# Will this change to a Trainium2 kernel pass its check?

The kernel runs 3 model parts in a row (whispd, granmoe, helium) on the 8 cores of one Trainium2 chip. It is written with Tile and Bass and kept as a source tree under src/, which a build step joins into one file. The check builds it, runs it in the instruction-level simulator with the race detector on, and compares the outputs with a reference. The source before the change passes.

## The change

~~~diff
--- a/src/common/stream.py
+++ b/src/common/stream.py
@@ -1,17 +1,21 @@
-RING = 8
+RING, TRICKLE = 8, 2
 class Load:
-    def __init__(self, name, dst, src, after=()):
-        self.name, self.dst, self.src, self.after = name, dst, src, after
+    def __init__(self, name, dst, src, after=(), trickle=False):
+        self.name, self.dst, self.src, self.after, self.trickle = name, dst, src, after, trickle
 def slot(k, i):
     return k.sem(f"stream.{i % RING}")
-def issue(k, loads, first):
-    for i, load in enumerate(loads, first):
+def complete(k, engine, i):
+    engine.wait_ge(slot(k, i), 16 * (i // RING + 1))
+def issue(k, loads):
+    for i, load in enumerate(loads):
         for name, count in load.after:
             k.sp.wait_ge(k.sem(name), count)
-        if i >= RING:
-            k.sp.wait_ge(slot(k, i), 16 * (i // RING))
+        ahead = i - (TRICKLE if load.trickle else RING)
+        if ahead >= 0:
+            complete(k, k.sp, ahead)
+        if load.trickle and i >= RING:
+            complete(k, k.sp, i - RING)
         k.sp.dma_start(out=load.dst, in_=load.src).then_inc(slot(k, i), 16)
 def need(k, engine, index, name):
-    i = index[name]
-    engine.wait_ge(slot(k, i), 16 * (i // RING + 1))
+    complete(k, engine, index[name])
 
--- a/src/granmoe/experts.py
+++ b/src/granmoe/experts.py
@@ -6,22 +6,24 @@
 from src.common.transpose import turn
 from src.granmoe import tokens
 from src.granmoe.config import EXPERTS
-BLOCK = (0, 0, 2, 2, 2, 2, 6, 6)
+from src.granmoe.loads import TRICKLE
+def block(e, matrix, slot):
+    return slot // 2 * 2 if (e, matrix) in TRICKLE else (0, 0, 2, 2, 2, 2, 6, 6)[slot]
 def products(k, e, slots, index):
     t, ring, order = k.t, e % 2, tokens.ORDER
-    begun = {BLOCK[slot] for slot in order[: order.index(slots[0])]}
+    seen = {(w, block(e, w, slot)) for w in ("wg", "wu") for slot in order[: order.index(slots[0])]}
     for slot in slots:
         if e == 0:
             tokens.ready(k, k.pe, slot)
         for w, bank, done, used in (("wg", 4, "moe.g", "moe.silu"), ("wu", 6, "moe.u", "moe.hid")):
             if slot == order[0] and e >= 2:
                 wait(k, k.pe, (used, e - 1))
-            if BLOCK[slot] not in begun:
-                need(k, k.pe, index, f"{w}{e}.{BLOCK[slot]}")
+            if (w, block(e, w, slot)) not in seen:
+                need(k, k.pe, index, f"{w}{e}.{block(e, w, slot)}")
+                seen.add((w, block(e, w, slot)))
             last = k.pe.matmul(k.ps[bank + ring][:, :], lhsT=t.h_m[:, slot, :], rhs=getattr(t, f"{w}{e}")[:, slot, :], start=slot == order[0], stop=slot == order[-1], skip_group_check=True)
             if slot == order[-1]:
                 last.then_inc(k.sem(done), 1)
-        begun.add(BLOCK[slot])
 def hidden(k, e):
     t, ring = k.t, e % 2
     wait(k, k.act, ("moe.g", e + 1), ("moe.hid", max(e - 1, 0)), ("moe.rs", 2))
--- a/src/granmoe/loads.py
+++ b/src/granmoe/loads.py
@@ -4,18 +4,18 @@
     gain = k.ins["granmoe_g_m"]
     rows = [(k.t.moe_gain_in[:, s : s + n], gain[f : f + 128 * n].rearrange("(p c) -> p c", c=n)) for s, f, n in BLOCKS]
     return rows + [(k.t.gates[:], k.ins["granmoe_gates"][:, :])]
-GATES = {
-    (2, "wu"): [("heads2", 32), ("heads2.left", 32)],
-    (3, "wu"): [("y0", 48)],
-}
+GATES = {(2, "wu"): [("heads2", 32), ("heads2.left", 32)]}
+TRICKLE = ((2, "wg"), (3, "wg"), (3, "wu"))
 def weights(k):
     out = []
     for e in range(EXPERTS):
         for short, name in (("wg", "gate"), ("wu", "up")):
-            src, dst = k.ins["granmoe_w_" + name], getattr(k.t, f"{short}{e}")
+            src, dst, trickle = k.ins["granmoe_w_" + name], getattr(k.t, f"{short}{e}"), (e, short) in TRICKLE
             for s, f, n in BLOCKS:
-                after = GATES.get((e, short), ()) if s == 0 else ()
-                out.append(Load(f"{short}{e}.{s}", dst[:, s : s + n, :], src[e, f : f + 128 * n, :].rearrange("(p c) n -> p c n", c=n), after))
-        out.append(Load(f"wd{e}", getattr(k.t, f"wd{e}")[:], k.ins["granmoe_w_down"][e].rearrange("(p c) n -> p c n", c=4), GATES.get((e, "wd"), ())))
-    return out
+                rows, step = src[e, f : f + 128 * n, :].rearrange("(p c) n -> p c n", c=n), 2 if trickle else n
+                for c in range(0, n, step):
+                    after = GATES.get((e, short), ()) if s + c == 0 else ()
+                    out.append(Load(f"{short}{e}.{s + c}", dst[:, s + c : s + c + step, :], rows[:, c : c + step, :], after, trickle))
+        out.append(Load(f"wd{e}", getattr(k.t, f"wd{e}")[:], k.ins["granmoe_w_down"][e].rearrange("(p c) n -> p c n", c=4)))
+    return out[:-1], out[-1:]
 
--- a/src/main.py
+++ b/src/main.py
@@ -15,11 +15,11 @@
     slab, banks = arena.slab(nc)
     with slab, banks as psum:
         k = Context(tc, ins, psum, shared.PLACES + whispd_plan.PLACES + granmoe_plan.PLACES + helium_plan.PLACES)
-        with tc.tile_critical(name="stack"):
+        with tc.tile_critical(name="stack", no_gpsimd_drain=True):
             schedule.emit(k)
         y0, y1, y2 = outs
-        nc.sync.dma_start(out=y0[0:128, :], in_=k.t.y0[:])
-        nc.sync.dma_start(out=y0[128:192, :], in_=k.t.y0_rest[:])
+        nc.sync.dma_start(out=y2[:, :], in_=k.t.y2[:].rearrange("b r c -> b (r c)"))
+        nc.scalar.dma_start(out=y0[0:128, :], in_=k.t.y0[:])
         nc.sync.dma_start(out=y1[:, :], in_=k.t.y1[:])
-        nc.sync.dma_start(out=y2[:, :], in_=k.t.y2[:].rearrange("b r c -> b (r c)"))
+        nc.scalar.dma_start(out=y0[128:192, :], in_=k.t.y0_rest[:])
 
--- a/src/schedule.py
+++ b/src/schedule.py
@@ -1,4 +1,5 @@
 from src.common import consts, exchange, stream, tables, vectors, warm
+from src.common.order import wait
 from src.granmoe import combine, experts
 from src.granmoe import loads as granmoe_loads
 from src.granmoe import tokens as granmoe_tokens
@@ -8,8 +9,8 @@
 from src.helium import tokens as helium_tokens
 from src.whispd import biases, cross_attn, cross_kv, cross_q, handover, loads, mlp, norms, out_proj, qkv, self_attn
 def emit(k):
-    experts_weights, (projections, rest) = granmoe_loads.weights(k), helium_loads.weights(k)
-    every = loads.weights(k) + experts_weights[:-1] + projections + experts_weights[-1:] + rest
+    (experts_weights, last_down), (projections, rest) = granmoe_loads.weights(k), helium_loads.weights(k)
+    every = loads.weights(k) + experts_weights + projections + last_down + rest
     index = {load.name: i for i, load in enumerate(every)}
     enter(k, every)
     whispd(k, index)
@@ -18,14 +19,12 @@
     settle(k)
 def enter(k, every):
     vectors.fetch(k, k.sp, "kv", loads.group(k, "kv"))
-    vectors.fetch(k, k.act, "qkv", loads.group(k, "qkv"))
-    vectors.fetch(k, k.act, "gain", loads.group(k, "gain"))
-    stream.issue(k, every, 0)
+    stream.issue(k, every)
     tables.logs(k)
     k.locate()
     consts.emit(k)
     exchange.meet(k)
-    for name in ("cross", "mlp"):
+    for name in ("gain", "qkv", "cross", "mlp"):
         vectors.fetch(k, k.pool, name, loads.group(k, name))
     vectors.fetch(k, k.pool, "granmoe", granmoe_loads.vectors(k))
     vectors.fetch(k, k.pool, "helium", helium_loads.vectors(k))
@@ -33,9 +32,10 @@
     t = k.t
     k.pe.wait_ge(k.sem("consts.pool"), 1)
     warm.spin(k, 40)
-    norms.enter(k, index)
-    biases.emit(k)
-    qkv.seed(k)
+    wait(k, k.pe, ("vec.kv", 32), ("consts.dve", 2))
+    norms.statistics(k, index)
+    biases.emit(k, 0)
+    norms.enter(k)
     cross_kv.turned(k, 0, index)
     cross_kv.lifted(k, 0)
     for i in range(cross_kv.OWN):
@@ -46,6 +46,10 @@
         cross_kv.copies(k, i)
         if i == 0:
             norms.turn_in(k)
+        if i == 3:
+            wait(k, k.pe, ("vec.qkv", 48), ("ln_a.hi", 3))
+            qkv.seed(k)
+            biases.emit(k, 1)
         if i in (3, 5):
             cross_kv.piece(k, i // 4)
     qkv.emit(k, index)
@@ -62,7 +66,7 @@
     norms.other_gains(k)
     cross_q.seed(k)
     warm.spin(k, 24)
-    out_proj.project(k, "heads", index, "wo", t.mix_all)
+    out_proj.project(k, "heads", index, "wo", 2, t.mix_all)
     norms.before_cross(k, meanwhile=lambda: warm.spin(k, 30))
     cross_q.emit(k, index)
     out_proj.seed_bias(k)
@@ -72,7 +76,7 @@
     mlp.seed(k)
     warm.spin(k, 30, bank=3)
     consts.emit_folds(k)
-    out_proj.project(k, "heads2", index, "wco", t.mix_all2)
+    out_proj.project(k, "heads2", index, "wco", 6, t.mix_all2)
     norms.before_mlp(k, meanwhile=lambda: warm.spin(k, 30, bank=3))
     tables.gelu(k)
     mlp.up(k, index)
--- a/src/whispd/biases.py
+++ b/src/whispd/biases.py
@@ -2,23 +2,17 @@
 from src.common.matmul import row
 from src.common.order import wait
 from src.whispd.config import B_CK, B_CV, B_K, B_V, E
-def emit(k):
-    t, ps, ones = k.t, k.ps, k.t.ones
-    wait(k, k.pe, ("vec.kv", 32), ("vec.qkv", 48), ("consts.dve", 2))
-    for n, first in enumerate((B_CK, B_K)):
-        for h in range(3):
-            at = E if h == 1 else 0
-            last = row(k.pe, ps[6][at : at + E, 3 * n + h : 3 * n + h + 1], t.rows[0:1, first + h * E : first + h * E + E], ones[0:1, 0:1], opens=n == 0 and h < 2)
-    last.then_inc(k.sem("bias.pe"), 1)
-    for n, first in enumerate((B_CV, B_V)):
-        last = row(k.pe, ps[5][:, 192 * n : 192 * n + 192], ones[0:1, 0:128], t.rows[0:1, first : first + 192], opens=n == 0)
-    last.then_inc(k.sem("bias.pe"), 1)
-    wait(k, k.dve, ("bias.pe", 1))
-    by_column = ps[6][:, 0:6].rearrange("p (n h) -> p n h", n=2)
-    k.dve.tensor_copy(out=t.k_bias[0:E, :, 0:3:2], in_=by_column[0:E, :, 0:3:2]).then_inc(k.sem("bias.dve"), 1)
-    k.dve.tensor_copy(out=t.k_bias[E : 2 * E, :, 1], in_=by_column[E : 2 * E, :, 1]).then_inc(k.sem("bias.dve"), 1)
-    wait(k, k.dve, ("bias.pe", 2))
-    k.dve.tensor_copy(out=t.v_bias[:], in_=ps[5][:, 0:384].rearrange("p (n c) -> p n c", n=2)).then_inc(k.sem("bias.dve"), 1)
+def emit(k, n):
+    t, bank, ones = k.t, k.ps[(5, 3)[n]], k.t.ones
+    first_k, first_v = ((B_CK, B_CV), (B_K, B_V))[n]
+    for h in range(3):
+        at = E if h == 1 else 0
+        row(k.pe, bank[at : at + E, 192 + h : 193 + h], t.rows[0:1, first_k + h * E : first_k + h * E + E], ones[0:1, 0:1], opens=h < 2)
+    row(k.pe, bank[:, 0:192], ones[0:1, 0:128], t.rows[0:1, first_v : first_v + 192], opens=True).then_inc(k.sem("bias.pe"), 1)
+    wait(k, k.dve, ("bias.pe", n + 1))
+    k.dve.tensor_copy(out=t.k_bias[0:E, n, 0:3:2], in_=bank[0:E, 192:195:2]).then_inc(k.sem("bias.dve"), 1)
+    k.dve.tensor_copy(out=t.k_bias[E : 2 * E, n, 1:2], in_=bank[E : 2 * E, 193:194]).then_inc(k.sem("bias.dve"), 1)
+    k.dve.tensor_copy(out=t.v_bias[:, n, :], in_=bank[:, 0:192]).then_inc(k.sem("bias.dve"), 1)
 def keys_out(k, out, bank, n, width, sem):
     t, dve = k.t, k.dve
     both = bank[0:E, 0 : 2 * width].rearrange("e (h r) -> e h r", h=2)
--- a/src/whispd/loads.py
+++ b/src/whispd/loads.py
@@ -17,9 +17,9 @@
 }
 def group(k, name):
     return [vector(k, v) for v in GROUPS[name]]
-def _rows(k, dst, name, pieces=1, after=()):
+def _rows(k, dst, name, pieces=1, after=(), trickle=False):
     w, src, n = getattr(k.t, dst), k.ins["whispd_" + name].rearrange("(p c) n -> p c n", c=6), 6 // pieces
-    return [Load(f"{dst}.{i}", w[:, n * i : n * i + n, :], src[:, n * i : n * i + n, :], after if i == 0 else ()) for i in range(pieces)]
+    return [Load(f"{dst}.{i}", w[:, n * i : n * i + n, :], src[:, n * i : n * i + n, :], after if i == 0 else (), trickle) for i in range(pieces)]
 def weights(k):
     mem = k.ins["whispd_mem"].rearrange("(i p) d -> p i d", p=128)
     down = k.ins["whispd_w_down"].rearrange("(m p) n -> p m n", p=128)
@@ -36,8 +36,8 @@
         *_rows(k, "wv", "w_v"),
         *_rows(k, "wo", "w_o", 2),
         *_rows(k, "wcq", "w_cq"),
-        *_rows(k, "wco", "w_co", 2),
-        *_rows(k, "wup", "w_up", 2),
+        *_rows(k, "wco", "w_co", 6, trickle=True),
+        *_rows(k, "wup", "w_up", 6, trickle=True),
         *[Load(f"wdown.{i}", k.t.wdown[:, 3 * i : 3 * i + 3, :], down[:, 3 * i : 3 * i + 3, :], heads if i == 0 else ()) for i in range(2)],
     ]
 
--- a/src/whispd/mlp.py
+++ b/src/whispd/mlp.py
@@ -16,7 +16,7 @@
     return k.ps[4 + m // 3][:, m % 3 * 96 : m % 3 * 96 + 96]
 def up(k, index):
     t = k.t
-    for i in range(2):
+    for i in (4, 5):
         need(k, k.pe, index, f"wup.{i}")
     for m in range(6):
         for c in ORDER:
--- a/src/whispd/norms.py
+++ b/src/whispd/norms.py
@@ -5,12 +5,14 @@
 from src.whispd.out_proj import residual
 def _of(k, first):
     return k.t.gains[:, first : first + 6]
-def enter(k, index):
+def _tiles(k):
+    return [[(k.t.x[:, i, lo : lo + 384], lo, []) for lo in (0, 384)] for i in range(2)]
+def statistics(k, index):
+    need(k, k.dve, index, "x")
+    prenorm.statistics(k, "ln_a", _tiles(k))
+def enter(k):
     t = k.t
-    need(k, k.dve, index, "x")
-    tiles = [[(t.x[:, i, lo : lo + 384], lo, []) for lo in (0, 384)] for i in range(2)]
-    prenorm.statistics(k, "ln_a", tiles)
-    prenorm.normalize(k, "ln_a", tiles)
+    prenorm.normalize(k, "ln_a", _tiles(k))
     k.dve.wait_ge(k.sem("vec.gain"), 32)
     k.dve.tensor_copy(out=t.gains[:, 0:12], in_=t.gains_in[:, 0:12]).then_inc(k.sem("gains.dve"), 1)
     k.dve.wait_ge(k.sem("gains.dve"), 1)
--- a/src/whispd/out_proj.py
+++ b/src/whispd/out_proj.py
@@ -20,10 +20,10 @@
 def gather(k, name, src, out, after):
     wait(k, k.pool, after)
     exchange.within_half(k, name, lambda g, member: (out[32 * g : 32 * g + 32].rearrange("p j q -> p (j q)"), src[:]))
-def project(k, name, index, weights, mixed):
+def project(k, name, index, weights, pieces, mixed):
     w = getattr(k.t, weights)
-    for i in range(2):
-        need(k, k.pe, index, f"{weights}.{i}")
+    need(k, k.pe, index, f"{weights}.{pieces - 2}")
+    need(k, k.pe, index, f"{weights}.{pieces - 1}")
     exchange.landed(k, k.pe, name, 32)
     for bank, lo, hi in HALVES:
         chain(k.pe, k.ps[bank][0:ROWS, 0 : hi - lo], [(mixed[:, j, :], w[:, j, lo:hi]) for j in range(6)]).then_inc(k.sem(name + ".pe"), 1)
--- a/src/whispd/qkv.py
+++ b/src/whispd/qkv.py
@@ -20,6 +20,7 @@
             last = chain(pe, out, [(getattr(t, name)[:, c, cols], t.h_t[:, c, :]) for c in range(6)], opens=bank == 2 and i == 0)
         last.then_inc(done, 1)
     need(k, pe, index, "wv.0")
+    wait(k, pe, ("bias.dve", 6))
     for j in range(2):
         last = chain(pe, ps[3][0:ROWS, j * 192 : j * 192 + 192], [(t.h_t[:, c, j * 96 : j * 96 + 96], t.wv[:, c, :]) for c in range(6)], opens=j == 0)
     last.then_inc(done, 1)
@@ -31,7 +32,7 @@
     both = ps[4][0:E, 0:384].rearrange("e (h q) -> e h q", h=2)
     k.act.copy(out=t.queries[0:E, 0:3:2, :], in_=both[:, :, mine]).then_inc(act, 1)
     k.act.copy(out=t.queries[0:E, 1, :], in_=ps[4][E : 2 * E, mine]).then_inc(act, 1)
-    k.dve.wait_ge(k.sem("qkv.pe"), 2)
+    wait(k, k.dve, ("qkv.pe", 2), ("bias.dve", 6))
     biases.keys_out(k, t.keys[0:E], ps[2], 1, 192, dve)
     k.dve.wait_ge(k.sem("qkv.pe"), 3)
     by_head = lambda ap, j: ap.rearrange("r (j h e) -> r j h e", j=j, h=3)
~~~

## Review

The diff rewrites stream.issue, drops the y0 gate on expert 3's wu load and reorders biases and norms in schedule.py. Starting from the schedule.py hunk: in what order do the stages stand before the change, and what waits on consts and vec groups are there among them?

~~~text
$ cat -n src/schedule.py | sed -n '1,80p'
1	from src.common import consts, exchange, stream, tables, vectors, warm
2	from src.granmoe import combine, experts
3	from src.granmoe import loads as granmoe_loads
4	from src.granmoe import tokens as granmoe_tokens
5	from src.helium import attend, cache, fold, output
6	from src.helium import loads as helium_loads
7	from src.helium import qkv as helium_qkv
8	from src.helium import tokens as helium_tokens
9	from src.whispd import biases, cross_attn, cross_kv, cross_q, handover, loads, mlp, norms, out_proj, qkv, self_attn
10	def emit(k):
11	    experts_weights, (projections, rest) = granmoe_loads.weights(k), helium_loads.weights(k)
12	    every = loads.weights(k) + experts_weights[:-1] + projections + experts_weights[-1:] + rest
13	    index = {load.name: i for i, load in enumerate(every)}
14	    enter(k, every)
15	    whispd(k, index)
16	    granmoe(k, index)
17	    helium(k, index)
18	    settle(k)
19	def enter(k, every):
20	    vectors.fetch(k, k.sp, "kv", loads.group(k, "kv"))
21	    vectors.fetch(k, k.act, "qkv", loads.group(k, "qkv"))
22	    vectors.fetch(k, k.act, "gain", loads.group(k, "gain"))
23	    stream.issue(k, every, 0)
24	    tables.logs(k)
25	    k.locate()
26	    consts.emit(k)
27	    exchange.meet(k)
28	    for name in ("cross", "mlp"):
29	        vectors.fetch(k, k.pool, name, loads.group(k, name))
30	    vectors.fetch(k, k.pool, "granmoe", granmoe_loads.vectors(k))
31	    vectors.fetch(k, k.pool, "helium", helium_loads.vectors(k))
32	def whispd(k, index):
33	    t = k.t
34	    k.pe.wait_ge(k.sem("consts.pool"), 1)
35	    warm.spin(k, 40)
36	    norms.enter(k, index)
37	    biases.emit(k)
38	    qkv.seed(k)
39	    cross_kv.turned(k, 0, index)
40	    cross_kv.lifted(k, 0)
41	    for i in range(cross_kv.OWN):
42	        if i + 1 < cross_kv.OWN:
43	            cross_kv.turned(k, i + 1, index)
44	            cross_kv.lifted(k, i + 1)
45	        cross_kv.products(k, i, index)
46	        cross_kv.copies(k, i)
47	        if i == 0:
48	            norms.turn_in(k)
49	        if i in (3, 5):
50	            cross_kv.piece(k, i // 4)
51	    qkv.emit(k, index)
52	    self_attn.scores(k)
53	    warm.spin(k, 6)
54	    self_attn.maxima(k)
55	    self_attn.shift(k)
56	    warm.spin(k, 8)
57	    self_attn.mix(k)
58	    warm.spin(k, 8)
59	    self_attn.turned(k)
60	    out_proj.gather(k, "heads", t.mix_t, t.mix_all, ("self.dve", 5))
61	    out_proj.seed_x(k, index)
62	    norms.other_gains(k)
63	    cross_q.seed(k)
64	    warm.spin(k, 24)
65	    out_proj.project(k, "heads", index, "wo", t.mix_all)
66	    norms.before_cross(k, meanwhile=lambda: warm.spin(k, 30))
67	    cross_q.emit(k, index)
68	    out_proj.seed_bias(k)
69	    cross_attn.emit(k)
70	    cross_attn.finish(k)
71	    out_proj.gather(k, "heads2", t.mix_t2, t.mix_all2, ("cross.mix_t", 1))
72	    mlp.seed(k)
73	    warm.spin(k, 30, bank=3)
74	    consts.emit_folds(k)
75	    out_proj.project(k, "heads2", index, "wco", t.mix_all2)
76	    norms.before_mlp(k, meanwhile=lambda: warm.spin(k, 30, bank=3))
77	    tables.gelu(k)
78	    mlp.up(k, index)
79	    mlp.quarter(k)
80	    tables.logs(k)
~~~

schedule.py lines 36 to 38 place norms.enter before biases.emit and qkv.seed; the lines do not show who sets the consts and vec counts. From the diff's waits on vec.kv, vec.qkv, consts.dve, ln_a.hi and bias.dve: which lines set or wait on these, and which use t.ones, k_bias, v_bias and t.rows?

~~~text
$ grep -rnE 'consts\.(dve|pool|act)|"vec\.|bias\.(dve|pe)|k_bias|v_bias|t\.rows|\bones\b|ln_a|gains\.dve' src
src/schedule.py:34:    k.pe.wait_ge(k.sem("consts.pool"), 1)
src/common/consts.py:6:    p, d = k.sem("consts.pool"), k.sem("consts.dve")
src/common/consts.py:14:    dve.memset(t.ones[:], 1.0).then_inc(d, 1)
src/common/consts.py:17:    wait(k, pool, ("consts.dve", 1))
src/common/consts.py:19:        wait(k, pool, ("consts.pool", step))
src/common/consts.py:23:        wait(k, pool, ("consts.pool", step))
src/common/consts.py:26:    t, dve, d = k.t, k.dve, k.sem("consts.dve")
src/common/plan.py:5:    ("ones", [1, 192], BF16),
src/common/vectors.py:3:        engine.dma_start(out=out, in_=src).then_inc(k.sem(f"vec.{group}"), 16)
src/common/matmul.py:6:def row(pe, out, ones, bias, opens=False):
src/common/matmul.py:7:    return chain(pe, out, [(ones, bias)], opens)
src/whispd/cross_q.py:8:    wait(k, k.pe, ("vec.cross", 64), ("self.dve", 5))
src/whispd/cross_q.py:10:        row(k.pe, out, k.t.rows[0:1, B_CQ + cols.start : B_CQ + cols.stop], k.t.ones[0:1, 0:96], opens=i == 0)
src/whispd/cross_kv.py:26:        wait(k, k.pe, ("bias.dve", 3))
src/whispd/cross_kv.py:36:    k.dve.tensor_tensor(out=t.values_c[:, i, :, 0:E], in0=by_head(ps[:, 256:448]), in1=by_head(t.v_bias[:, 0, :]), op=ADD).then_inc(out, 1)
src/whispd/handover.py:22:    wait(k, k.pe, ("consts.dve", 7))
src/whispd/mlp.py:12:        row(k.pe, _hidden(k, m), t.rows[0:1, B_UP + 128 * m : B_UP + 128 * m + 128], t.ones[0:1, 0:96], opens=m % 3 == 0)
src/whispd/mlp.py:14:        row(k.pe, k.ps[6 + bank][0:ROWS, 0 : hi - lo], t.quarter[0:1, 0:96], t.rows[0:1, B_DOWN + lo : B_DOWN + hi], opens=True)
src/whispd/biases.py:6:    t, ps, ones = k.t, k.ps, k.t.ones
src/whispd/biases.py:7:    wait(k, k.pe, ("vec.kv", 32), ("vec.qkv", 48), ("consts.dve", 2))
src/whispd/biases.py:11:            last = row(k.pe, ps[6][at : at + E, 3 * n + h : 3 * n + h + 1], t.rows[0:1, first + h * E : first + h * E + E], ones[0:1, 0:1], opens=n == 0 and h < 2)
src/whispd/biases.py:12:    last.then_inc(k.sem("bias.pe"), 1)
src/whispd/biases.py:14:        last = row(k.pe, ps[5][:, 192 * n : 192 * n + 192], ones[0:1, 0:128], t.rows[0:1, first : first + 192], opens=n == 0)
src/whispd/biases.py:15:    last.then_inc(k.sem("bias.pe"), 1)
src/whispd/biases.py:16:    wait(k, k.dve, ("bias.pe", 1))
src/whispd/biases.py:18:    k.dve.tensor_copy(out=t.k_bias[0:E, :, 0:3:2], in_=by_column[0:E, :, 0:3:2]).then_inc(k.sem("bias.dve"), 1)
src/whispd/biases.py:19:    k.dve.tensor_copy(out=t.k_bias[E : 2 * E, :, 1], in_=by_column[E : 2 * E, :, 1]).then_inc(k.sem("bias.dve"), 1)
src/whispd/biases.py:20:    wait(k, k.dve, ("bias.pe", 2))
src/whispd/biases.py:21:    k.dve.tensor_copy(out=t.v_bias[:], in_=ps[5][:, 0:384].rearrange("p (n c) -> p n c", n=2)).then_inc(k.sem("bias.dve"), 1)
src/whispd/biases.py:25:    wide = t.k_bias[0:E, n, 0:3:2].rearrange("e (h o) -> e h o", o=1).broadcast_to([E, 2, width])
src/whispd/biases.py:27:    dve.tensor_scalar(out=out[:, 1, :], in0=bank[E : 2 * E, 0:width], scalar1=t.k_bias[E : 2 * E, n, 1:2], scalar2=None, op0=ADD).then_inc(sem, 1)
src/whispd/plan.py:21:    ("k_bias", [128, 2, 3], F32),
src/whispd/plan.py:22:    ("v_bias", [128, 2, 192], BF16),
src/whispd/self_attn.py:11:    wait(k, pe, ("consts.pool", 5), ("qkv.act", 2), ("qkv.dve", 2))
src/whispd/self_attn.py:49:    wait(k, pe, ("consts.dve", 3))
src/whispd/out_proj.py:10:    wait(k, k.pe, ("vec.cross", 64))
src/whispd/out_proj.py:15:        row(k.pe, out, k.t.ones[0:1, 0:96], k.t.rows[0:1, B_O + lo : B_O + hi])
src/whispd/out_proj.py:17:    wait(k, k.pe, ("vec.mlp", 80), ("ln_c.dve", 5), ("ln_c.act", 3))
src/whispd/out_proj.py:19:        row(k.pe, k.ps[bank][0:ROWS, 0 : hi - lo], k.t.ones[0:1, 0:96], k.t.rows[0:1, B_CO + lo : B_CO + hi])
src/whispd/loads.py:10:    return k.t.rows[0:1, ROWS[name] : ROWS[name] + src.shape[0]], as_row(src[:])
(58 lines in all)
~~~

The printed lines name cross_kv.py:26 as a reader of bias.dve 3 and biases.py:7 to 21 as the old single pass; the output stopped at 40 of 58 lines. The new biases.emit(k, 0) fills bank 5 and biases.emit(k, 1) bank 3 inside the loop. From cross_kv.py:26: which banks do turned, lifted, products and piece use, and what do they wait on?

~~~text
$ cat -n src/whispd/cross_kv.py | sed -n '1,70p'
1	from src.common import exchange
2	from src.common.kinds import ADD
3	from src.common.matmul import chain
4	from src.common.order import wait
5	from src.common.stream import need
6	from src.common.transpose import turn
7	from src.whispd import biases
8	from src.whispd.config import E, HEADS
9	from src.whispd.qkv import pair_and_third
10	OWN = 6
11	PIECES = ((0, 4), (4, 6))
12	def turned(k, i, index):
13	    t = k.t
14	    need(k, k.pe, index, f"mem.{(0, 1, 1, 3, 3, 3)[i]}")
15	    wait(k, k.pe, ("kv.mem_t", i))
16	    turn(k.pe, [(k.pb[7][:, c * 128 : c * 128 + 128], t.mem[:, i, c:768:6]) for c in range(6)], t.ident).then_inc(k.sem("kv.turned"), 1)
17	def lifted(k, i):
18	    t = k.t
19	    wait(k, k.act, ("kv.turned", i + 1), ("kv.pe", max(i - 1, 0)))
20	    k.act.copy(out=t.mem_t[:, i % 2], in_=k.pb[7][:, 0:768].rearrange("p (c r) -> p c r", c=6)).then_inc(k.sem("kv.mem_t"), 1)
21	def products(k, i, index):
22	    t, ps, mem_t = k.t, k.ps[5 + i % 2], k.t.mem_t[:, i % 2]
23	    if i == 0:
24	        need(k, k.pe, index, "wck.0")
25	        need(k, k.pe, index, "wcv.0")
26	        wait(k, k.pe, ("bias.dve", 3))
27	    wait(k, k.pe, ("kv.out", max(3 * i - 3, 0)), ("kv.mem_t", i + 1))
28	    for n, (out, cols) in enumerate(pair_and_third(ps, 128)):
29	        chain(k.pe, out, [(t.wck[:, c, cols], mem_t[:, c, :]) for c in range(6)], opens=n == 0)
30	    chain(k.pe, ps[:, 256:448], [(mem_t[:, c, :], t.wcv[:, c, :]) for c in range(6)]).then_inc(k.sem("kv.pe"), 1)
31	def copies(k, i):
32	    t, ps, out = k.t, k.ps[5 + i % 2], k.sem("kv.out")
33	    wait(k, k.dve, ("kv.pe", i + 1))
34	    biases.keys_out(k, t.keys_c[0:E, i], ps, 0, 128, out)
35	    by_head = lambda ap: ap.rearrange("r (h e) -> r h e", h=HEADS)
36	    k.dve.tensor_tensor(out=t.values_c[:, i, :, 0:E], in0=by_head(ps[:, 256:448]), in1=by_head(t.v_bias[:, 0, :]), op=ADD).then_inc(out, 1)
37	def piece(k, n):
38	    t, (lo, hi) = k.t, PIECES[n]
39	    wait(k, k.pool, ("kv.out", 3 * hi))
40	    flat = lambda ap: ap.rearrange("p i h e -> p (i h e)")
41	    exchange.across_halves(k, f"kv.in{n}", [
42	        (flat(t.keys_c[0:E, OWN + lo : OWN + hi]), flat(t.keys_c[0:E, lo:hi])),
43	        (flat(t.values_c[:, OWN + lo : OWN + hi]), flat(t.values_c[:, lo:hi])),
44	    ])
~~~

The grep put uses of consts.pool and consts.dve at consts.py lines 6 to 26; the diff moves the gain and qkv fetches to the Pool queue, and has the first bias pass wait for vec.kv 32 and consts.dve 2, the second also for vec.qkv 48. From consts.py:14 and 17: what do consts.emit and its helpers write, in which engine order, and who counts what?

~~~text
$ cat -n src/common/consts.py | sed -n '1,45p'
1	from src.common.kinds import ADD, FREE, GE, NE
2	from src.common.order import wait
3	HIDDEN = -float(2**100)
4	def emit(k):
5	    t, pool, dve = k.t, k.pool, k.dve
6	    p, d = k.sem("consts.pool"), k.sem("consts.dve")
7	    dve.memset(t.ident[:], 0.0)
8	    dve.memset(t.mask[:, 0:192], 0.0)
9	    dve.memset(t.mask[:, 192:288], HIDDEN)
10	    dve.memset(t.mask_t[:, 0:2, :], 0.0)
11	    dve.memset(t.mask_t[:, 2, :], HIDDEN).then_inc(d, 1)
12	    dve.memset(t.ones_col[:], 1.0)
13	    dve.memset(t.quarter[:], 0.25)
14	    dve.memset(t.ones[:], 1.0).then_inc(d, 1)
15	    dve.memset(t.values[:, :, :, 64], 1.0)
16	    dve.memset(t.values_c[:, 0:6, :, 64], 1.0).then_inc(d, 1)
17	    wait(k, pool, ("consts.dve", 1))
18	    for step, (out, op, sign, n) in enumerate(((t.ident[:], NE, 1, 128), (t.mask[:, 96:192], GE, 1, 96), (t.mask_t[:, 1, :], GE, -1, 96))):
19	        wait(k, pool, ("consts.pool", step))
20	        fill = 1.0 if op == NE else HIDDEN
21	        pool.affine_select(out=out, in_=out, compare_op=op, fill=fill, base=0, pattern=[[-sign, n]], channel_multiplier=sign).then_inc(p, 1)
22	    for step, out in enumerate((t.keys[64:65], t.keys_c[64:65]), 3):
23	        wait(k, pool, ("consts.pool", step))
24	        pool.memset(out, 1.0).then_inc(p, 1)
25	def emit_folds(k):
26	    t, dve, d = k.t, k.dve, k.sem("consts.dve")
27	    with k.nc.allow_low_precision(reason="sums of one 1 and zeros"):
28	        for out, rows, n in ((t.fold24, 96, 24), (t.fold16, 128, 16), (t.fold3, 24, 3)):
29	            copies = t.ident[0:rows, 0:rows].rearrange("r (c i) -> r i c", i=n)
30	            dve.tensor_reduce(out=out[:], in_=copies, axis=FREE, op=ADD).then_inc(d, 1)
31	        dve.tensor_tensor(out=t.batch[:], in0=t.ident[0:64, 0:24], in1=t.ident[0:64, 32:56], op=ADD).then_inc(d, 1)
~~~

cross_kv.py:16 to 36 show bank 7 for turned and banks 5 and 6 for products, gated on bias.dve 3; consts.py:7 to 24 show ones counted by consts.dve 2 in DVE order. Open hazard: the diff drops the y0 48 gate on wu3. From that hunk: where are wu3, wg2, wg3, wup, wco and the y0 count placed, written and waited on?

~~~text
$ grep -rnE 'wu3|wg3|wg2|wu2|"wup"|"wco"|"wdown"|"y0"|heads2|mem_t"|"mem"|"y0_rest"|"wu|"wg|"wd' src
src/schedule.py:71:    out_proj.gather(k, "heads2", t.mix_t2, t.mix_all2, ("cross.mix_t", 1))
src/schedule.py:75:    out_proj.project(k, "heads2", index, "wco", t.mix_all2)
src/schedule.py:117:    sent = {"meet": 16, "heads": 32, "kv.in0": 16, "kv.in1": 16, "heads2": 32, "slices": 32, "x2_in": 16, "x2": 16, "y1_in": 16, "mix_h": 16, "y1": 8}
src/schedule.py:119:    exchange.left_by_some(k, "y0", 64, handover.READERS)
src/schedule.py:120:    exchange.left_by_some(k, "y0_rest", 8, handover.OTHERS)
src/schedule.py:121:    exchange.at_root(k, ("y0_rest", 24), ("y1", 64))
src/whispd/cross_attn.py:38:    wait(k, k.pe, ("cross.exp", u - 1) if u >= 2 else ("kv.mem_t", 6))
src/whispd/cross_kv.py:15:    wait(k, k.pe, ("kv.mem_t", i))
src/whispd/cross_kv.py:20:    k.act.copy(out=t.mem_t[:, i % 2], in_=k.pb[7][:, 0:768].rearrange("p (c r) -> p c r", c=6)).then_inc(k.sem("kv.mem_t"), 1)
src/whispd/cross_kv.py:27:    wait(k, k.pe, ("kv.out", max(3 * i - 3, 0)), ("kv.mem_t", i + 1))
src/whispd/handover.py:30:    exchange.to_all(k, "y0", _cut(k, t.y0, 0, READ))
src/whispd/handover.py:31:    exchange.to_root(k, "y0_rest", _cut(k, t.y0_rest, READ, 192))
src/whispd/mlp.py:20:        need(k, k.pe, index, f"wup.{i}")
src/whispd/mlp.py:39:        need(k, k.pe, index, f"wdown.{i}")
src/whispd/plan.py:8:    ("mem", [128, 6, 768], BF16),
src/whispd/plan.py:13:    ("wco", [128, 6, 768], BF16),
src/whispd/plan.py:14:    ("wup", [128, 6, 768], BF16),
src/whispd/plan.py:15:    ("wdown", [128, 6, 768], BF16),
src/whispd/plan.py:45:    ("mem_t", [128, 2, 6, 128], BF16),
src/whispd/plan.py:49:    ("y0", [128, 768], BF16),
src/whispd/plan.py:61:OVER_MEM, _ = lay("state", AT["mem_t"] + 1536, [("y0_rest", [64, 768], BF16)])
src/whispd/loads.py:39:        *_rows(k, "wco", "w_co", 2),
src/whispd/loads.py:40:        *_rows(k, "wup", "w_up", 2),
src/whispd/loads.py:41:        *[Load(f"wdown.{i}", k.t.wdown[:, 3 * i : 3 * i + 3, :], down[:, 3 * i : 3 * i + 3, :], heads if i == 0 else ()) for i in range(2)],
src/whispd/norms.py:30:    prenorm.residual(k, "ln_m", residual(k, "heads2"), _of(k, c.GAIN_M), _of(k, c.BIAS_M), 2, k.t.h_t[:, :, 0:96], meanwhile)
src/granmoe/tokens.py:16:    exchange.landed(k, k.pe, "y0", 48)
src/granmoe/tokens.py:46:    exchange.landed(k, k.pool, "y0", 48)
src/granmoe/experts.py:16:        for w, bank, done, used in (("wg", 4, "moe.g", "moe.silu"), ("wu", 6, "moe.u", "moe.hid")):
src/granmoe/experts.py:37:        exchange.left(k, k.dve, ("slices", 32), ("heads", 32), ("heads2", 32))
src/granmoe/experts.py:41:    need(k, k.pe, index, f"wd{e}")
src/granmoe/experts.py:44:        last = chain(k.pe, k.ps[n][:, :], [(t.hidden_t[:, e % 2, c, :], getattr(t, f"wd{e}")[:, c, 512 * n : 512 * n + 512]) for c in range(4)], opens=e == 0)
src/granmoe/plan.py:4:EXPERTS, _ = lay("experts", 0, [(f"{n}{e}", [128, 4, 1024] if n == "wd" else [128, 8, 512], BF16) for e in range(4) for n in ("wg", "wu", "wd")])
src/granmoe/plan.py:33:assert FAR_END <= before.AT["mem_t"] + 1536
src/granmoe/loads.py:8:    (2, "wu"): [("heads2", 32), ("heads2.left", 32)],
src/granmoe/loads.py:9:    (3, "wu"): [("y0", 48)],
src/granmoe/loads.py:14:        for short, name in (("wg", "gate"), ("wu", "up")):
src/granmoe/loads.py:19:        out.append(Load(f"wd{e}", getattr(k.t, f"wd{e}")[:], k.ins["granmoe_w_down"][e].rearrange("(p c) n -> p c n", c=4), GATES.get((e, "wd"), ())))
~~~

granmoe/plan.py:4 lays wg, wu and wd of four experts from offset 0, and whispd/plan.py:8 to 61 places the first stage. From whispd/plan.py:61 and the mem, wco, wup and wdown entries: in what order and from what offsets do the tiles lie?

~~~text
$ cat -n src/whispd/plan.py | sed -n '1,70p'
1	from src.common import plan as shared
2	from src.common.arena import lay
3	from src.common.kinds import BF16, F32
4	STREAM, _ = lay("stream", 0, [
5	    ("wq", [128, 6, 192], BF16),
6	    ("wk", [128, 6, 192], BF16),
7	    ("wv", [128, 6, 192], BF16),
8	    ("mem", [128, 6, 768], BF16),
9	    ("wck", [128, 6, 192], BF16),
10	    ("wcv", [128, 6, 192], BF16),
11	    ("wo", [128, 6, 768], BF16),
12	    ("wcq", [128, 6, 192], BF16),
13	    ("wco", [128, 6, 768], BF16),
14	    ("wup", [128, 6, 768], BF16),
15	    ("wdown", [128, 6, 768], BF16),
16	])
17	CONSTS, CONSTS_END = lay("consts", shared.END, [
18	    ("rows", [1, 4224], BF16),
19	    ("gains_in", [128, 36], BF16),
20	    ("gains", [128, 36], F32),
21	    ("k_bias", [128, 2, 3], F32),
22	    ("v_bias", [128, 2, 192], BF16),
23	])
24	STATE, STATE_END = lay("state", 0, [
25	    ("x", [96, 2, 768], BF16),
26	    ("xn", [96, 2, 768], BF16),
27	    ("h_t", [128, 6, 192], BF16),
28	    ("ln_stats", [96, 2, 2, 6], F32),
29	    ("ln_mean", [96, 2, 2], F32),
30	    ("ln_rstd", [96, 2], F32),
31	    ("ln_shift", [96, 1], F32),
32	    ("neg", [96, 3], BF16),
33	    ("neg9", [96, 9], F32),
34	    ("inverse", [96, 3], F32),
35	    ("queries", [65, 3, 96], BF16),
36	    ("keys", [65, 3, 192], BF16),
37	    ("values", [96, 2, 3, 65], BF16),
38	    ("probs", [96, 2, 288], BF16),
39	    ("mixed", [96, 192], BF16),
40	    ("mix_t", [32, 576], BF16),
41	    ("mix_all", [128, 6, 96], BF16),
42	    ("queries_c", [65, 3, 96], BF16),
43	    ("keys_c", [65, 12, 3, 128], BF16),
44	    ("values_c", [128, 12, 3, 65], BF16),
45	    ("mem_t", [128, 2, 6, 128], BF16),
46	    ("mix_t2", [32, 576], BF16),
47	    ("mix_all2", [128, 6, 96], BF16),
48	    ("slices", [96, 768], BF16),
49	    ("y0", [128, 768], BF16),
50	])
51	AT = {name: at for name, _, _, _, at in STATE}
52	OVER_X, _ = lay("state", AT["x"], [("probs_c", [128, 3, 12, 96], BF16)])
53	OVER_PROBS, _ = lay("state", AT["x"], [("quarter_x", [96, 768], F32)])
54	OVER_KEYS, _ = lay("state", AT["keys_c"], [
55	    ("hid_t", [128, 6, 96], BF16),
56	    ("part", [96, 768], BF16),
57	])
58	OWN, OVER_END = lay("state", AT["keys_c"] + 7680, [("own", [24, 768], BF16)])
59	AT |= {name: at for name, _, _, _, at in OVER_KEYS}
60	assert OVER_END <= AT["values_c"]
61	OVER_MEM, _ = lay("state", AT["mem_t"] + 1536, [("y0_rest", [64, 768], BF16)])
62	PLACES = STREAM + CONSTS + STATE + OWN + OVER_MEM + OVER_X + OVER_PROBS + OVER_KEYS
~~~

whispd/plan.py:4 to 61 gives the tiles of the regions stream, consts and state, each laid from an offset of its own. From the import of src.common.arena on line 2: which base has each of the regions stream, experts and state, and how does lay round sizes?

~~~text
$ cat -n src/common/arena.py | sed -n '1,60p'
1	import math
2	from types import SimpleNamespace
3	from concourse import mybir
4	from src.common.kinds import BF16, F32, width
5	FIRST, END = 16512, 229344
6	REGIONS = {}
7	_at = 0
8	for _name, _size in (("stream", 61440), ("experts", 98304), ("consts", 12800), ("state", 40288)):
9	    REGIONS[_name] = (_at, _size)
10	    _at += _size
11	assert FIRST + _at <= END, FIRST + _at
12	def lay(region, start, rows):
13	    out, at = [], start
14	    for name, shape, dtype in rows:
15	        size = math.prod(shape[1:]) * width(dtype)
16	        out.append((name, shape, dtype, region, at))
17	        at += -(-size // 32) * 32
18	    assert at <= REGIONS[region][1], (region, start, at)
19	    return out, at
20	def place(nc, placings):
21	    t = SimpleNamespace()
22	    for name, shape, dtype, region, at in placings:
23	        tensor = nc.alloc_sbuf_tensor_at(name, list(shape), dtype, offset=FIRST + REGIONS[region][0] + at)
24	        setattr(t, name, tensor)
25	    return t
26	def banks(psum):
27	    wide = psum[:, :].bitcast(BF16)
28	    f32 = [psum[:, 512 * b : 512 * (b + 1)] for b in range(8)]
29	    b16 = [wide[:, 1024 * b : 1024 * (b + 1)] for b in range(8)]
30	    return f32, b16
31	def slab(nc):
32	    return (
33	        nc.sbuf_tensor("slab", [128, END - FIRST], mybir.dt.uint8),
34	        nc.psum_tensor("banks", [128, 8 * 512], F32),
35	    )
~~~

arena.py:8 gives stream 61440 bytes and experts 98304 bytes as separate regions, and granmoe/plan.py:4 fills experts with 12 tiles, so wu3 shares no bytes with whispd tiles. Loads queued behind wu3 also lost the y0 wait. From projections and rest in the schedule.py hunk: where are the helium weights laid, and what gates their loads?

~~~text
$ grep -rnE 'lay\(|Load\(|after|AT\[|GATES|BF16\)|heads = |return out|k\.sem\(f?"stream|opens' src/helium
src/helium/tokens.py:19:    chain(k.pe, out, [(t.squares[:, B * c : B * c + B], t.ones_col[:]) for c in range(CHUNKS)], opens=True).then_inc(k.sem("hel.pe"), 1)
src/helium/output.py:10:    chain(k.pe, k.ps[6][0:B, 0:256], [(t.ident[0:B, 0:B], t.x2[:, ds(k.at.pe_column, 256)])], opens=True)
src/helium/plan.py:5:STREAM, _ = lay("stream", 0, [
src/helium/plan.py:6:    ("wqkv", [128, 16, 512], BF16),
src/helium/plan.py:7:    ("woh", [128, 16, 256], BF16),
src/helium/plan.py:8:    ("k_cache", [128, 24, 128], BF16),
src/helium/plan.py:9:    ("v_cache", [128, 24, 128], BF16),
src/helium/plan.py:10:    ("keys_t", [128, 24, 130], BF16),
src/helium/plan.py:11:    ("q_sparse", [128, 1560], BF16),
src/helium/plan.py:12:    ("p_sparse", [128, 1560], BF16),
src/helium/plan.py:13:    ("x2_in", [24, 1024], BF16),
src/helium/plan.py:14:    ("x2", [24, 1024], BF16),
src/helium/plan.py:15:    ("mix_h", [24, 256], BF16),
src/helium/plan.py:16:    ("mix_ht", [16, 384], BF16),
src/helium/plan.py:17:    ("mix_hall", [128, 16, 24], BF16),
src/helium/plan.py:18:    ("y_own", [24, 256], BF16),
src/helium/plan.py:19:    ("y2", [24, 8, 256], BF16),
src/helium/plan.py:21:CONSTS, _ = lay("consts", before.CONSTS_END, [
src/helium/plan.py:22:    ("hel_gain_in", [128, 16], BF16),
src/helium/plan.py:24:    ("cos_in", [128, 1], BF16),
src/helium/plan.py:25:    ("sin_in", [128, 1], BF16),
src/helium/plan.py:27:    ("turned_cos", [128, 128], BF16),
src/helium/plan.py:28:    ("turn_all", [128, 128], BF16),
src/helium/plan.py:30:LOW, LOW_END = lay("state", before.LOW_END, [
src/helium/plan.py:31:    ("h_h", [128, 8, 24], BF16),
src/helium/plan.py:32:    ("squares", [128, 192], BF16),
src/helium/plan.py:34:    ("qkv", [24, 512], BF16),
src/helium/plan.py:35:    ("qk_t", [128, 72], BF16),
src/helium/plan.py:39:    ("shares", [64, 129], BF16),
src/helium/plan.py:40:    ("newest", [64, 24], BF16),
src/helium/plan.py:41:    ("newest_t", [24, 64], BF16),
src/helium/plan.py:43:FAR, _ = lay("state", whispd.STATE_END, [("second", [128, 2, 512], BF16)])
src/helium/plan.py:44:assert LOW_END <= whispd.AT["keys_c"]
src/helium/loads.py:18:            early.append(Load(f"w{name}_h.{h}", wqkv[:, h, :, lo:hi], proj(name)[:, h], READ))
src/helium/loads.py:19:    out.append(Load("k_cache", t.k_cache[:], cache("k"), READ))
src/helium/loads.py:20:    out.append(Load("v_cache", t.v_cache[:], cache("v"), READ))
src/helium/loads.py:21:    out.append(Load("woh", t.woh[:], k.ins["helium_w_o"].rearrange("(p j) n -> p j n", j=16), READ))
src/helium/attend.py:13:    chain(k.pe, out, [(t.q_sparse[:, PAIRS * b : PAIRS * b + PAIRS], t.keys_t[:, b, 0:KEYS]) for b in range(B)], opens=True).then_inc(k.sem("hel.pe"), 1)
src/helium/attend.py:39:    chain(k.pe, out, pairs + [(t.newest_t[:], t.qkv[:, 3 * E : 4 * E])], opens=True).then_inc(k.sem("hel.pe"), 1)
src/helium/qkv.py:25:    chain(pe, k.ps[6][:, 0:B], [(t.turn_all[:], t.qk_t[:, 0:B])], opens=True).then_inc(k.sem("hel.pe"), 1)
(41 lines in all)
~~~

helium/plan.py:5 to 19 lays wqkv, woh and the caches over the stream region, and helium/loads.py:18 to 21 gates them with READ, whose counts were not printed. From READ and from biases.emit(k, 1) in bank 3 and ln_a.hi: what is READ, which groups hold the bias rows, and who uses banks 2 to 5 and the default warm bank?

~~~text
$ grep -rnE 'READ = |\.hi"|\.lo"|def spin|pb\[|ps\[[345]\]|^    "(kv|qkv|gain)"|heads = |"proj|early\.append|def (seed|turn_in|turned_in|lands)|\(bank|for bank|bank =|bank=|landed\(|B_C?[KV] |ROWS =' src
src/schedule.py:73:    warm.spin(k, 30, bank=3)
src/schedule.py:76:    norms.before_mlp(k, meanwhile=lambda: warm.spin(k, 30, bank=3))
src/schedule.py:88:    warm.spin(k, 60, bank=4)
src/schedule.py:97:    warm.spin(k, 20, bank=3)
src/schedule.py:101:    warm.spin(k, 20, bank=4)
src/schedule.py:109:    warm.spin(k, 16, bank=4)
src/schedule.py:113:    warm.spin(k, 30, bank=7)
src/schedule.py:116:    exchange.landed(k, k.pool, "meet")
src/common/warm.py:1:def spin(k, count, bank=7):
src/common/warm.py:4:def spin_beside(k, count, bank, first):
src/common/exchange.py:27:def landed(k, engine, name, count=LANDED):
src/common/exchange.py:36:                landed(k, k.pool, name, count)
src/common/prenorm.py:40:            dst = k.pb[bank + part]
src/common/prenorm.py:46:        src = k.pb[bank][:, c * rows : (c + 1) * rows]
src/common/prenorm.py:47:        k.dve.tensor_scalar(out=out[:, c, :], in0=src, scalar1=gain[:, c : c + 1], scalar2=bias[:, c : c + 1], op0=MUL, op1=ADD).then_inc(k.sem(name + ".lo"), 1)
src/common/prenorm.py:50:        src = k.pb[bank + 1][:, (c - 3) * rows : (c - 2) * rows]
src/common/prenorm.py:51:        k.act.activation(out=out[:, c, :], in_=src, func=FN.Identity, scale=gain[:, c : c + 1], bias=bias[:, c : c + 1]).then_inc(k.sem(name + ".hi"), 1)
src/common/prenorm.py:59:    engine.wait_ge(k.sem(name + (".lo" if c < 3 else ".hi")), c % 3 + 1)
src/whispd/cross_attn.py:13:    bank = k.ps[2 + r % RING]
src/whispd/cross_attn.py:17:        exchange.landed(k, k.pe, f"kv.in{r - 1}", 16)
src/whispd/cross_attn.py:30:    src = k.ps[4][E : E + 1, h * 96 : h * 96 + 96]
src/whispd/cross_attn.py:34:    k.act.copy(out=k.t.queries_c[E : E + 1, h, :], in_=k.ps[4][E : E + 1, h * 96 : h * 96 + 96]).then_inc(k.sem("cross.row"), 1)
src/whispd/cross_attn.py:37:    bank = k.ps[SHIFTED[u % 2]]
src/whispd/cross_attn.py:41:        last = k.pe.matmul(bank[:, i * 96 : i * 96 + 96], lhsT=t.keys_c[:, 4 * j + i, h, :], rhs=t.queries_c[:, h, :], start=i == 0, stop=True, skip_group_check=True)
src/whispd/cross_attn.py:85:    turn(k.pe, [(k.pb[2][0:32, j * 96 : j * 96 + 96], t.mixed[:, j:192:6]) for j in range(6)], t.ident).then_inc(k.sem("cross.turned"), 1)
src/whispd/cross_attn.py:87:    k.dve.tensor_copy(out=t.mix_t2[:], in_=k.pb[2][0:32, 0:576]).then_inc(k.sem("cross.mix_t"), 1)
src/whispd/cross_q.py:7:def seed(k):
src/whispd/cross_q.py:9:    for i, (out, cols) in enumerate(pair_and_third(k.ps[4], 96)):
src/whispd/cross_q.py:12:    t, ps = k.t, k.ps[4]
src/whispd/cross_kv.py:16:    turn(k.pe, [(k.pb[7][:, c * 128 : c * 128 + 128], t.mem[:, i, c:768:6]) for c in range(6)], t.ident).then_inc(k.sem("kv.turned"), 1)
src/whispd/cross_kv.py:20:    k.act.copy(out=t.mem_t[:, i % 2], in_=k.pb[7][:, 0:768].rearrange("p (c r) -> p c r", c=6)).then_inc(k.sem("kv.mem_t"), 1)
src/whispd/handover.py:5:OWN, READ = 24, 128
src/whispd/handover.py:20:    warm.spin(k, 24, bank=4)
src/whispd/handover.py:21:    exchange.landed(k, k.pe, "slices", 32)
src/whispd/handover.py:23:    for bank, lo, hi in HALVES:
src/whispd/handover.py:28:    k.dve.tensor_copy(out=t.own[:, 512:768], in_=k.ps[3][0:OWN, 0:256]).then_inc(k.sem("hand.dve"), 1)
src/whispd/config.py:5:B_Q, B_K, B_V, B_CQ, B_CK, B_CV = (192 * i for i in range(6))
src/whispd/mlp.py:9:def seed(k):
src/whispd/mlp.py:13:    for bank, lo, hi in HALVES:
src/whispd/mlp.py:34:    for bank, lo, hi in HALVES:
(109 lines in all)
~~~

The output stopped at 40 of 109 lines: helium's READ and the groups were not shown, config.py:5 gives the bias offsets, and prenorm.py:40 to 59 give lo on DVE and hi on ACT. From helium/loads.py:18 to 21: what is READ, which gates the helium loads now that wu3's y0 48 wait no longer stands ahead on the queue?

~~~text
$ cat -n src/helium/loads.py | sed -n '1,26p'
1	from src.common.stream import Load
2	READ = (("moe.turned", 2),)
3	def vectors(k):
4	    t = k.t
5	    rows = [(t.hel_gain_in[:].rearrange("p (h c) -> p h c", h=2), k.ins["helium_g_a"].rearrange("(h p c) -> p h c", h=2, c=8))]
6	    for out, name in ((t.cos_in, "cos"), (t.sin_in, "sin")):
7	        src = k.ins["helium_" + name].rearrange("o i -> i o")
8	        rows += [(out[odd:128:2, :], src) for odd in (0, 1)]
9	    return rows
10	def weights(k):
11	    t = k.t
12	    wqkv = t.wqkv[:].rearrange("p (h c) n -> p h c n", h=2)
13	    proj = lambda name: k.ins["helium_w_" + name].rearrange("(h p c) n -> p h c n", h=2, c=8)
14	    cache = lambda name: k.ins[f"helium_{name}_past"].rearrange("b o s e -> s (b o) e")
15	    early, out = [], []
16	    for name, lo, hi in (("q", 0, 256), ("k", 256, 384), ("v", 384, 512)):
17	        for h in range(2):
18	            early.append(Load(f"w{name}_h.{h}", wqkv[:, h, :, lo:hi], proj(name)[:, h], READ))
19	    out.append(Load("k_cache", t.k_cache[:], cache("k"), READ))
20	    out.append(Load("v_cache", t.v_cache[:], cache("v"), READ))
21	    out.append(Load("woh", t.woh[:], k.ins["helium_w_o"].rearrange("(p j) n -> p j n", j=16), READ))
22	    return early, out
~~~

READ is moe.turned 2, and the lines so far do not show who counts it. Two points from the diff still need the library: the second opening of a bank in biases.emit after its column results, and no_gpsimd_drain in main.py. What do the library sources say of a matmul start on an already written PSUM bank and of that flag?

~~~text
$ grep -rnE 'no_gpsimd_drain|skip_group_check|pending.?zero|zero.?region|accumulation.?group|start_tensor|psum_group' lib/concourse
(library or docs, not printed)
~~~

integration.py line 2758, in the docstring of one collective's code, names for its section's exit under the flag a drain of the engines other than GpSimd; the library lines did not show what a start does to written PSUM data. From both points, still open: what do the docs say of the exit barrier, of no_gpsimd_drain, and of start=True inside a bank that holds finished results?

~~~text
$ grep -rnE 'gpsimd_drain|tile_critical.*(exit|barrier|drain|end|engine)|critical.*(exit|barrier|drain)|start=True|pending|has.written|zero region|2 ?KB? ?(bank|region)|accumulate (flag|bit)' docs
(library or docs, not printed)
~~~

06-advanced-details.md:154 and 02-psum.md:14 answer the PSUM question: on TRN2 a start clears the flags, not the data, of its bank in the quadrants that it writes, and then overwrites its own output. 02-tile.md:135 says that the engines of a section without done= drain at its exit, but the printed text did not settle whether the output queues still wait for GpSimd under the flag, so this stays open. What does the check give for the changed kernel?

## Verdict

1. Changes: paced loads, no y0 wait on wu3, split biases, gain and qkv fetches on Pool, no GpSimd drain, reordered output queues.
2. wu3: arena.py:8 separates stream from experts, and granmoe/plan.py:4 lays all twelve expert tiles without overlap. helium tiles over stream keep READ, moe.turned 2 (helium/loads.py:2, 18-21); its incrementer was not read, so that cover is likely.
3. Pacing: the new issue waits for i-2 and i-8 on one queue, so pieces 4 and 5 imply pieces 0 to 3, and no later load on a slot precedes its wait.
4. Pool cycle: Pool waits for consts.dve 1 (consts.py:17), which DVE gives at line 11, emitted in enter before DVE's vec.gain wait. PE gets ones at line 14. No cycle on these lines.
5. Banks: copies before bias.dve 3 free bank 5 (cross_kv.py:26). Bank 3 has ln_a.hi 3 before and bias.dve 6 after; turn_in's bank was not read, and its low half is likely covered by kv.out 6 (cross_kv.py:27).
6. The second opening clears flags, not column data (06-advanced-details.md:154), so the copies read correct biases.
7. Open: exit ordering with GpSimd undrained, and the vector groups' rows. The exit weighs most; likely harmless.

Forecast: passes.

## The check

~~~text
tile_stack_whispd_granmoe_helium.py: 46 modules, 1503 lines
Relative error of output 0 in the simulator: 4.667e-03
Relative error of output 1 in the simulator: 5.049e-03
Relative error of output 2 in the simulator: 6.017e-03
1 passed
~~~

## What the pass rests on

The check passed with output errors of 4.667e-03, 5.049e-03 and 6.017e-03. The diff has PE wait for pieces 4 and 5 of wup and wco while the chains read six, so the depth of 2 in stream.issue may carry the order. From that point: what do the docs say of the order of two DMAs started on one queue?

~~~text
$ grep -rnE 'race detector|RaceCondition|same queue|one queue|in order.*DMA|DMA.*in order|FIFO|complete out of order' docs
(library or docs, not printed)
~~~

The diff alone showed stream.issue so far, and src/ now holds the changed kernel. From the first hunk of the diff: how do the lines of stream.py stand now, which line holds the depth of 2, and does it occur once, so that changing it takes away just the wait for load i-2?

~~~text
$ cat -n src/common/stream.py | sed -n '1,21p'
1	RING, TRICKLE = 8, 2
2	class Load:
3	    def __init__(self, name, dst, src, after=(), trickle=False):
4	        self.name, self.dst, self.src, self.after, self.trickle = name, dst, src, after, trickle
5	def slot(k, i):
6	    return k.sem(f"stream.{i % RING}")
7	def complete(k, engine, i):
8	    engine.wait_ge(slot(k, i), 16 * (i // RING + 1))
9	def issue(k, loads):
10	    for i, load in enumerate(loads):
11	        for name, count in load.after:
12	            k.sp.wait_ge(k.sem(name), count)
13	        ahead = i - (TRICKLE if load.trickle else RING)
14	        if ahead >= 0:
15	            complete(k, k.sp, ahead)
16	        if load.trickle and i >= RING:
17	            complete(k, k.sp, i - RING)
18	        k.sp.dma_start(out=load.dst, in_=load.src).then_inc(slot(k, i), 16)
19	def need(k, engine, index, name):
20	    complete(k, engine, index[name])
~~~

05-dma-engines.md:425 answers the queue question: within one queue of one DMA engine, a later descriptor's completion shows that an earlier one has read, not that it has written. stream.py:1 holds the depth of 2 once, and line 13 uses it for the paced loads. Question for this run: does the kernel fail if paced loads wait for load i-8 alone?

The depth TRICKLE = 2 in stream.py:1 guards the six-piece loads of wco and wup. SP starts piece i after piece i-2 has completed, so PE's waits for pieces 4 and 5 in out_proj.project and mlp.up also cover pieces 0 to 3. With depth 8, SP waits for load i-8 alone. PE's chains over wco should then read pieces whose DMA writes nothing orders, and the race detector should stop the run.

~~~diff
--- a/src/common/stream.py
+++ b/src/common/stream.py
@@ -1,4 +1,4 @@
-RING, TRICKLE = 8, 2
+RING, TRICKLE = 8, 8
 class Load:
     def __init__(self, name, dst, src, after=(), trickle=False):
         self.name, self.dst, self.src, self.after, self.trickle = name, dst, src, after, trickle
~~~

The build should succeed and the run should fail with a RaceCondition between PE's matmul read of wco in the heads2 projection and the DMA write of one of its first four pieces.

~~~text
tile_stack_whispd_granmoe_helium.py: 46 modules, 1503 lines
Relative error of output 0 in the simulator: 4.667e-03
Relative error of output 1 in the simulator: 5.049e-03
Relative error of output 2 in the simulator: 6.017e-03
1 passed
~~~

The run answered no: with depth 8 the kernel passed with the same errors, so the wait for load i-2 did not carry the safety, and the cause is not shown. 05-dma-engines.md:131 speaks of HWDGE ordering. What do the lines there say of DMAs from one engine, which could explain the pass?

~~~text
$ cat -n docs/trainium-docs/engines/05-dma-engines.md | sed -n '127,137p'
(library or docs, not printed)
~~~

The next candidate is the diff's new wait for bias.dve 6 on PE, ahead of the value chain in bank 3 that the second bias pass now uses. From the qkv.py hunk: what else does PE wait on before that chain, and does any of it already follow DVE's copies out of bank 3?

~~~text
$ cat -n src/whispd/qkv.py | sed -n '1,46p'
1	from src.common.kinds import ADD, ds
2	from src.common.matmul import chain, row
3	from src.common.order import wait
4	from src.common.stream import need
5	from src.whispd import biases
6	from src.whispd.config import B_Q, E, ROWS
7	def pair_and_third(bank, n):
8	    return ((bank[:, 0:n], slice(0, 2 * E)), (bank[0:E, n : 2 * n], slice(2 * E, 3 * E)))
9	def seed(k):
10	    wait(k, k.pe, ("vec.qkv", 48), ("consts.dve", 2))
11	    for i, (out, cols) in enumerate(pair_and_third(k.ps[4], 192)):
12	        row(k.pe, out, k.t.rows[0:1, B_Q + cols.start : B_Q + cols.stop], k.t.ones[0:1, 0:192], opens=i == 0)
13	def emit(k, index):
14	    t, ps, pe = k.t, k.ps, k.pe
15	    done = k.sem("qkv.pe")
16	    wait(k, pe, ("ln_a.lo", 3), ("ln_a.hi", 3))
17	    for bank, name in ((4, "wq"), (2, "wk")):
18	        need(k, pe, index, name + ".0")
19	        for i, (out, cols) in enumerate(pair_and_third(ps[bank], 192)):
20	            last = chain(pe, out, [(getattr(t, name)[:, c, cols], t.h_t[:, c, :]) for c in range(6)], opens=bank == 2 and i == 0)
21	        last.then_inc(done, 1)
22	    need(k, pe, index, "wv.0")
23	    wait(k, pe, ("bias.dve", 6))
24	    for j in range(2):
25	        last = chain(pe, ps[3][0:ROWS, j * 192 : j * 192 + 192], [(t.h_t[:, c, j * 96 : j * 96 + 96], t.wv[:, c, :]) for c in range(6)], opens=j == 0)
26	    last.then_inc(done, 1)
27	    copies(k)
28	def copies(k):
29	    t, ps, act, dve = k.t, k.ps, k.sem("qkv.act"), k.sem("qkv.dve")
30	    k.act.wait_ge(k.sem("qkv.pe"), 1)
31	    mine = ds(k.at.act_rows, 96)
32	    both = ps[4][0:E, 0:384].rearrange("e (h q) -> e h q", h=2)
33	    k.act.copy(out=t.queries[0:E, 0:3:2, :], in_=both[:, :, mine]).then_inc(act, 1)
34	    k.act.copy(out=t.queries[0:E, 1, :], in_=ps[4][E : 2 * E, mine]).then_inc(act, 1)
35	    wait(k, k.dve, ("qkv.pe", 2), ("bias.dve", 6))
36	    biases.keys_out(k, t.keys[0:E], ps[2], 1, 192, dve)
37	    k.dve.wait_ge(k.sem("qkv.pe"), 3)
38	    by_head = lambda ap, j: ap.rearrange("r (j h e) -> r j h e", j=j, h=3)
39	    wide = by_head(t.v_bias[0:ROWS, 1, :], 1).broadcast_to([ROWS, 2, 3, E])
40	    k.dve.tensor_tensor(out=t.values[:, :, :, 0:E], in0=by_head(ps[3][0:ROWS, 0:384], 2), in1=wide, op=ADD).then_inc(dve, 1)
~~~

05-dma-engines.md:131 says a semaphore increment lands after earlier writes of the same DMA engine, which likely explains the pass. qkv.py:16 to 22 show no wait that follows the second bias copies; products(5) stops at kv.out 12, from copies before them. Question for this run: does the kernel fail without qkv.py:23?

The wait for bias.dve 6 in qkv.py:23 guards PSUM bank 3. The change puts the rows of the second bias pass there, DVE copies them into k_bias and v_bias, and PE then overwrites the bank with the value chain of qkv.emit. PE's other waits before that chain include ln_a.lo 3, ln_a.hi 3, the weight loads and kv.out 12 (cross_kv.py:27), and DVE issues those bias copies after copies(3), which gives kv.out 12. Without the wait nothing read orders PE's write after DVE's reads of bank 3, so the race detector should stop the run.

~~~diff
--- a/src/whispd/qkv.py
+++ b/src/whispd/qkv.py
@@ -20,7 +20,6 @@
             last = chain(pe, out, [(getattr(t, name)[:, c, cols], t.h_t[:, c, :]) for c in range(6)], opens=bank == 2 and i == 0)
         last.then_inc(done, 1)
     need(k, pe, index, "wv.0")
-    wait(k, pe, ("bias.dve", 6))
     for j in range(2):
         last = chain(pe, ps[3][0:ROWS, j * 192 : j * 192 + 192], [(t.h_t[:, c, j * 96 : j * 96 + 96], t.wv[:, c, :]) for c in range(6)], opens=j == 0)
     last.then_inc(done, 1)
~~~

The build should succeed and the run should fail with a RaceCondition on PSUM bank 3 between PE's value matmul in qkv.emit and a DVE tensor_copy of the second bias pass.

~~~text
tile_stack_whispd_granmoe_helium.py: 46 modules, 1502 lines
E   concourse.bass_interp.WorkerRaceCondition: Worker process crashed during simulation: 1 (exit code 1), 2 (exit code 1), 3 (exit code 1), 4 (exit code 1), 5 (exit code 1), 6 (exit code 1), 7 (exit code 1), 8 (exit code 1)
E   Worker 1 raised bass_rust.PsumBankConflict: PSUM bank conflict (core 0): PE WRITE(banks) and the earlier DVE READ(banks) both use PSUM bank 3, partitions 0-31, and nothing orders them: the earlier instruction is DVE instruction #42 and engine PE is only synchronized with DVE instructions through #39. Two engines may not access one 2048-byte PSUM bank within the same 32-partition quadrant at the same time, reads included and whether or not their bytes overlap (here partitions 0-127 on DVE and 0-95 on PE): the bank is one single-ported RAM per partition and the hardware does not arbitrate. On trn2 the NEFF runs to completion and NRT reports TRAINIUM_NC_ERROR_TYPE_PSUM_COLLISION (NRT_EXEC_COMPLETED_WITH_ERR, code 1004), a colliding read can return corrupted data and a colliding Activation or DVE write is mostly dropped; measured for every pairing of a PE write, an Activation read or write and a DVE read or write in one block, clean across quadrants and across banks. Order the two with a semaphore wait, or put them on different banks. (neuron-cc's scheduler fences such pairs, in a pa
E   Prior Instruction I-704 : DVE TensorCopy out=[dt.bfloat16@timed_kernel/v_bias_119_set+192:[[384, 128], [1, 192]]] in=[dt.float32@banks_set+1536:[[4096, 128], [1, 192]]]  update:S[bias.dve]++1 layer=timed_kernel
E   Current Instruction I-3871 :  PE Matmult wait:S[stream.0]>=32 out=[dt.float32@banks_set+1536:[[4096, 96], [1, 192]]] in=[dt.bfloat16@timed_kernel/wv_106_set:[[1152, 128], [1, 192]], dt.bfloat16@timed_kernel/h_t_122_set:[[1152, 128], [1, 96]]] start_tensor_calc=True stop_tensor_calc=False tile_size=(128, 128) tile_position=(0, 0)  layer=timed_kernel
E   Prior READ AP: PhysicalAccessPattern(ap=[[4096, 128], [1, 192]], offset=1536, dtype=dt.float32, dynamic_ap_info=None, memref='banks', memsetref='banks_set', shape_register=None, bass_ap=None)
E   Current WRITE AP: PhysicalAccessPattern(ap=[[4096, 96], [1, 192]], offset=1536, dtype=dt.float32, dynamic_ap_info=None, memref='banks', memsetref='banks_set', shape_register=None, bass_ap=None)
E   Prior Instruction Traceback:
E     File "test_sim_stack_whispd_granmoe_helium.py", line 1161, in test_tile_stack_whispd_granmoe_helium
E       _rtest()
E     File "test_sim_stack_whispd_granmoe_helium.py", line 867, in test_tile_stack_whispd_granmoe_helium
E       _ret = tile_stack_whispd_granmoe_helium_kernel(tc, ins, outs)
E     File "src/main.py:19, in tile_stack_whispd_granmoe_helium_kernel
E       schedule__emit(k)
E     File "src/schedule.py:16, in schedule__emit
E       schedule__whispd(k, index)
E     File "src/schedule.py:52, in schedule__whispd
E       whispd_biases__emit(k, 1)
E     File "src/whispd/biases.py:15, in whispd_biases__emit
E       k.dve.tensor_copy(out=t.v_bias[:, n, :], in_=bank[:, 0:192]).then_inc(k.sem("bias.dve"), 1)
E   Current Instruction Traceback:
E     File "test_sim_stack_whispd_granmoe_helium.py", line 1161, in test_tile_stack_whispd_granmoe_helium
E       _rtest()
E     File "test_sim_stack_whispd_granmoe_helium.py", line 867, in test_tile_stack_whispd_granmoe_helium
E       _ret = tile_stack_whispd_granmoe_helium_kernel(tc, ins, outs)
E     File "src/main.py:19, in tile_stack_whispd_granmoe_helium_kernel
E       schedule__emit(k)
E     File "src/schedule.py:16, in schedule__emit
E       schedule__whispd(k, index)
E     File "src/schedule.py:55, in schedule__whispd
E       whispd_qkv__emit(k, index)
E     File "src/whispd/qkv.py:24, in whispd_qkv__emit
E       last = common_matmul__chain(pe, ps[3][0:whispd_config__ROWS, j * 192 : j * 192 + 192], [(t.h_t[:, c, j * 96 : j * 96 + 96], t.wv[:, c, :]) for c in range(6)], opens=j == 0)
E     File "src/common/matmul.py:4, in common_matmul__chain
E       last = pe.matmul(out, lhsT=lhs_t, rhs=rhs, start=opens and i == 0, stop=i == len(pairs) - 1, skip_group_check=True)
E   (The other workers' errors are in this exception's `raised`, and on stderr.)
1 failed
~~~

## Why

In the passing kernel the second bias pass puts its rows in PSUM bank 3, DVE copies them into k_bias and v_bias, and PE overwrites the bank with the value chain in src/whispd/qkv.py after waiting for bias.dve 6. With that wait removed, the run failed with PsumBankConflict between PE's write and DVE's copy into v_bias. The runs do not isolate the dropped y0 gate, no_gpsimd_drain or the new queues.

The first try slipped in taking TRICKLE = 2 as the guard of the wco and wup pieces: with 8 the check passed with the same errors, and the run does not show why.

PE's overwrite of a bank from which DVE had copied bias rows held with a bias.dve wait ahead of it; in bank 3 it failed once that wait was removed.

Read before the verdict: src/schedule.py:1-80, src/whispd/cross_kv.py:1-70, src/common/consts.py:1-45, src/whispd/plan.py:1-70, src/common/arena.py:1-60, src/helium/loads.py:1-26.
